# Will this change to a Trainium2 kernel pass its check?

The kernel runs 3 model parts in a row (switch, bloom560, glmedge) on the 8 cores of one Trainium2 chip. It is written with Tile and Bass and kept as a source tree under src/, which a build step joins into one file. The check builds it, runs it in the instruction-level simulator with the race detector on, and compares the outputs with a reference. The source before the change passes.

## The change

~~~diff
--- a/src/bloom560/prepare.py
+++ b/src/bloom560/prepare.py
@@ -24,6 +24,8 @@
         out = a.alibi2[:, h, :]
         last = g.affine_select(out=out, in_=out, pattern=[[-1, 1024]], compare_op=ALU.is_ge, fill=-BIG, base=896, channel_multiplier=1)
     pool(last)
+    for _ in range(4):
+        yield
     scaled = None
     for t in range(KIN + 1):
         if scaled is not None:
--- a/src/bloom560/sections.py
+++ b/src/bloom560/sections.py
@@ -37,9 +37,9 @@
         prepare.pad(k)
         warm(k, 3, 10)
         rest(k, "z2t")
-        load.load_up(k, (2, 3))
+        load.load_up(k, (1, 2, 3))
         load.load_row_biases(k)
-        load.load_down(k, range(4))
+        load.load_down(k, (0, 1))
         attention.attention(k)
 def project(k):
     nc = k.nc
@@ -51,6 +51,7 @@
     ):
         touch(k, pe="wo2 wu2_0 wu2_1 wu2_2 wu2_3 wd2_0 wd2_1", act="hid2", dve="z3 h3t")
         rest(k, "mix2")
+        load.load_down(k, (2, 3))
         glm_load.load_gate_up(k)
         outproj.begin(k)
         warm(k, 2, 4)
--- a/src/switch/sections.py
+++ b/src/switch/sections.py
@@ -91,8 +91,6 @@
         act="ps zeros junk_s rr h1",
         dve="ps gown mown rank sel pos16 selg gall mall sums mine owner split nrow nrowb cnt row16 val compact count comb expand h1 rr colv ba2 bx2",
     ):
-        rest(k, "mix1b")
-        bloom_load.load_qkv(k)
         masked = route.masks(k)
         outproj.begin(k)
         touch(k, pe="wo1", act="sent", dve="h1", bank=6, spare=5)
@@ -123,9 +121,10 @@
         warm(k, 6, 2)
         tail = k.pool(nc.gpsimd.memset(a.hid1[:, :, experts.SLOTS :], 0.0))
         rest(k, "sent")
+        bloom_load.load_qkv(k)
         got_down = load.load_expert(k, "down")
         bloom_load.load_out_projection(k)
-        bloom_load.load_up(k, (0, 1))
+        bloom_load.load_up(k, (0,))
         ready = experts.compaction(k)
         aside = chain(prepare.alongside(k), route.overflow(k))
         hid = experts.gate_up(k, ready, aside)
~~~

## Review

The diff moves load_qkv behind rest(k, "sent"), moves chunk 1 from one load_up call to the other, splits the load_down call in two, and adds four yields in prepare.py. One hunk is in src/switch/sections.py. Which statements stand between the old and the new place of bloom_load.load_qkv, and what do the section's tile lists name?

~~~text
$ cat -n src/switch/sections.py | sed -n '75,150p'
75	        queries = qkv.queries(k, 0, first_q, on_act=True)
76	        for b in range(3):
77	            x.out(1, b)
78	        second_k = qkv.project(k, qkv.K, 1, x)
79	        k.pool.wait(nc.vector, first)
80	        own = qkv.own(k, 0, queries)
81	        keys.append(qkv.keys(k, 1, second_k, on_act=True))
82	        for ticket in got_b:
83	            nc.vector.wait_ge(*ticket)
84	        k.pool.wait(nc.tensor, got_w[qkv.V])
85	        attention.Attention(k, x, ones, {0: [*keys, (k.dve, own)]}, late).run()
86	def dispatch(k):
87	    a = k.a
88	    with section(
89	        k, "switch_dispatch",
90	        pe="ps ident selg compact xo got1a got1b wo1 sel h1 zeros below mown owner mine ones split blocks nrowb six eight sloperow",
91	        act="ps zeros junk_s rr h1",
92	        dve="ps gown mown rank sel pos16 selg gall mall sums mine owner split nrow nrowb cnt row16 val compact count comb expand h1 rr colv ba2 bx2",
93	    ):
94	        rest(k, "mix1b")
95	        bloom_load.load_qkv(k)
96	        masked = route.masks(k)
97	        outproj.begin(k)
98	        touch(k, pe="wo1", act="sent", dve="h1", bank=6, spare=5)
99	        counted = route.count(k, masked)
100	        outproj.project_own(k, 0)
101	        route.sender(k, counted)
102	        outproj.project_own(k, 1)
103	        route.gated(k)
104	        ready = route.receiver(k)
105	        outproj.select(k, outproj.project_shared(k))
106	        finished(k, k.act, "sent")
107	        finished(k, k.dve, "sent")
108	        warm(k, 6, 2)
109	        rows = columns.turn_rest(k, a.bank(7)[:, 420:])
110	        route.turn(k, ready)
111	        columns.copy_rest(k, a.bank(7)[:, 420:], rows)
112	        warm(k, 6, 6)
113	def expert(k):
114	    nc, a = k.nc, k.a
115	    with section(
116	        k, "switch_experts",
117	        pe="ps sent_in compact hc w_e_gate w_e_up hid1 w_e_down expand eo zeros",
118	        act="ps zeros colv hc relu1 eo back wraw2 wqkv2",
119	        dve="ps colv cnt ncmax flag hc relu1 hid1 eo back alibi2 wqkv2 wext2",
120	        pool="hid1 alibi2",
121	    ):
122	        touch(k, pe="compact", act="hc relu1", dve="hid1", spare=5)
123	        warm(k, 6, 2)
124	        tail = k.pool(nc.gpsimd.memset(a.hid1[:, :, experts.SLOTS :], 0.0))
125	        rest(k, "sent")
126	        got_down = load.load_expert(k, "down")
127	        bloom_load.load_out_projection(k)
128	        bloom_load.load_up(k, (0, 1))
129	        ready = experts.compaction(k)
130	        aside = chain(prepare.alongside(k), route.overflow(k))
131	        hid = experts.gate_up(k, ready, aside)
132	        for _ in aside:
133	            pass
134	        experts.expand(k, hid, experts.down(k, hid, tail, got_down))
135	        warm(k, 2, 4)
~~~

Between the two places stand masks, outproj.begin, the select path and the section border at line 115; the diff also drops rest(k, "mix1b"). The hunks call load_qkv, load_up and load_down, which likely stand in bloom560's load module. Which tiles and stream do those loaders use?

~~~text
$ cat -n src/bloom560/load.py | sed -n '1,70p'
1	def load_qkv(k):
2	    st, a, ins = k.stream, k.a, k.ins
3	    for i, name in enumerate("qkv"):
4	        w = ins[f"bloom560_w_{name}"]
5	        st.load(a.wraw2, a.wraw2[:, i, :, :], w[0:768, :].rearrange("(p k) c -> p k c", p=128))
6	        st.load(a.wext2, a.wext2[0:42, i, :, :], w[768:1020, :].rearrange("(p k) c -> p k c", p=42))
7	        st.load(a.wext2, a.wext2[42:43, i, 0:4, :], w[1020:1024, :].rearrange("(p k) c -> p k c", p=1))
8	def load_out_projection(k):
9	    w = k.ins["bloom560_w_o"][:, :].rearrange("(k p) c -> p k c", p=128)
10	    for h in range(2):
11	        k.stream.load(k.a.wo2, k.a.wo2[:, 4 * h : 4 * h + 4, :], w[:, 4 * h : 4 * h + 4, :])
12	def load_up(k, chunks):
13	    w = k.ins["bloom560_w_up"][:, :].rearrange("(p c k) f -> c p k f", p=128, k=2)
14	    for c in chunks:
15	        tile = getattr(k.a, f"wu2_{c}")
16	        k.stream.load(tile, tile[:], w[c, :, :, :])
17	def load_down(k, chunks):
18	    w = k.ins["bloom560_w_down"][:, :].rearrange("(c p k) f -> c p k f", p=128, k=4)
19	    for c in chunks:
20	        tile = getattr(k.a, f"wd2_{c}")
21	        k.stream.load(tile, tile[:], w[c, :, :, :])
22	def load_row_biases(k):
23	    for i, name in enumerate(("b_o", "b_down")):
24	        k.stream.load(k.a.brow2, k.a.brow2[0:1, i, :], k.ins[f"bloom560_{name}"][:].unsqueeze(0))
~~~

Load_qkv at lines 1-7 fills wraw2 and wext2 on k.stream; load_out_projection, load_up and load_down fill wo2, wu2 and wd2 there too. Another hunk is in src/bloom560/prepare.py. How does the reader of wraw2 and wext2 wait there, and which yields pace it?

~~~text
$ cat -n src/bloom560/prepare.py | sed -n '1,70p'
1	from src.bloom560.config import BIG, KIN
2	from src.common import columns
3	from src.common.arena import BF
4	from src.common.kernel import ACTF, ALU
5	def zero(k):
6	    a, g = k.a, k.nc.gpsimd
7	    return k.pool(g.memset(a.wext2[:, :, 4:6, :], 0.0))
8	def pad(k):
9	    a, v = k.a, k.nc.vector
10	    k.act.wait(v, k.act.n)
11	    v.memset(a.qa2[64:128, :], 0.0)
12	    v.memset(a.qb2[0:64, :], 0.0)
13	    k.dve(v.memset(a.v2[:, :, :, 64:65], 1.0))
14	def alongside(k):
15	    a, g, v, s, pool, dve, act = k.a, k.nc.gpsimd, k.nc.vector, k.nc.scalar, k.pool, k.dve, k.act
16	    ints = a.alibi2[:, 1, :].bitcast(a.counti.dtype)
17	    pool.wait(v, pool(g.iota(ints, pattern=[[1, 1024]], base=-896, channel_multiplier=-1)))
18	    dve.wait(v, dve(v.tensor_scalar_mul(a.alibi2[:, 0, :], ints, columns.slope(a, 0))))
19	    yield
20	    scaled = dve(v.tensor_scalar_mul(a.alibi2[:, 1, :], ints, columns.slope(a, 1)))
21	    yield
22	    dve.wait(g, scaled)
23	    for h in range(2):
24	        out = a.alibi2[:, h, :]
25	        last = g.affine_select(out=out, in_=out, pattern=[[-1, 1024]], compare_op=ALU.is_ge, fill=-BIG, base=896, channel_multiplier=1)
26	    pool(last)
27	    scaled = None
28	    for t in range(KIN + 1):
29	        if scaled is not None:
30	            act.wait(v, scaled)
31	            out = a.wqkv2[0:43, t - 1, :, :]
32	            dve(v.scalar_tensor_tensor(out, a.wext2[0:43, :, t - 1, :], columns.ext(a, "bloom560_g_a", t - 1), out, op0=ALU.mult, op1=ALU.add))
33	        if t < KIN:
34	            scaled = act(s.activation(a.wqkv2[:, t, :, :], a.wraw2[:, :, t, :], ACTF.Copy, scale=columns.six(a, "bloom560_g_a", t)))
35	        yield
36	def bias_sums(k):
37	    nc, a = k.nc, k.a
38	    columns.turn(k, a.bank(7))
39	    for m in range(3):
40	        out = a.bank(5)[:, m : m + 1]
41	        for t in range(KIN):
42	            nc.tensor.matmul(out, a.wraw2[:, m, t, :], a.ba2[:, t : t + 1], start=t == 0, stop=False)
43	        for t in range(KIN):
44	            last = nc.tensor.matmul(out, a.wext2[0:43, m, t, :], a.bx2[0:43, t : t + 1], start=False, stop=t == KIN - 1)
45	    return k.pe(last)
46	def biases(k, summed):
47	    a, v, dve = k.a, k.nc.vector, k.dve
48	    k.pe.wait(v, summed)
49	    dve.wait(v, dve(v.tensor_copy(a.cols[:], a.bank(7).bitcast(BF)[:, 0 : columns.NT])))
50	    at = columns.AT["bloom560_b_q"]
51	    dve.wait(v, dve(v.tensor_tensor(a.bias2[:, 0:3], a.bank(5)[:, 0:3], a.cols[:, at : at + 3], op=ALU.add)))
52	    dve(v.tensor_scalar(a.bias2[:, 3:4], a.bias2[:, 0:1], 0.125, None, op0=ALU.mult))
~~~

The same load.py lines show each loader of that file going through k.stream, and rest(k, ...) is the call removed or moved past. Where are rest and the stream used across the tree?

~~~text
$ grep -rnE 'def rest|rest\(k|def stream|\.stream\b|class Stream|def finished|finished\(k|stream\.ready|mix1b|"sent"|mix2' src
src/bloom560/sections.py:6:from src.common.stream import rest
src/bloom560/sections.py:25:        finished(k, k.dve, "z2t")
src/bloom560/sections.py:31:        act="ps zeros bias2 qa2 vt2 v2 s2 negm2 p2 pt2 mix2",
src/bloom560/sections.py:32:        dve="ps bias2 qa2 qb2 k2 v2 alibi2 negm2 s2 pt2 rec2 nat2 mix2",
src/bloom560/sections.py:36:        touch(k, pe="wqkv2", act="qa2 vt2 v2 p2", dve="k2 qb2 s2 mix2")
src/bloom560/sections.py:39:        rest(k, "z2t")
src/bloom560/sections.py:53:        rest(k, "mix2")
src/bloom560/sections.py:61:        finished(k, k.act, "h3t")
src/bloom560/sections.py:62:        finished(k, k.dve, "h3t")
src/bloom560/sections.py:77:        finished(k, k.act, "ps", "hid2", "cols")
src/bloom560/sections.py:84:            finished(k, k.dve, f"pp_{half}")
src/bloom560/sections.py:86:                finished(k, k.dve, "ps")
src/bloom560/sections.py:103:        finished(k, k.act, "ps", "r3", "gate3")
src/bloom560/sections.py:104:        finished(k, k.dve, "ps", "junk3", "r3", "z4")
src/bloom560/sections.py:106:        finished(k, k.act, "w3u")
src/bloom560/plan.py:15:    **stack(A0 + 22_016, ("zall2_0", [8, 6, 64], BF), ("zall2_1", [8, 6, 64], BF), ("mix2", [8, 128], BF), ("got2", [8, 128], BF)),
src/bloom560/attention.py:38:        return spread(self.k.a.mix2[64 * (g % 2) : 64 * (g % 2) + 64, :, 64 * (g // 2) : 64 * (g // 2) + 64], i, n, turned)
src/bloom560/load.py:2:    st, a, ins = k.stream, k.a, k.ins
src/bloom560/load.py:11:        k.stream.load(k.a.wo2, k.a.wo2[:, 4 * h : 4 * h + 4, :], w[:, 4 * h : 4 * h + 4, :])
src/bloom560/load.py:16:        k.stream.load(tile, tile[:], w[c, :, :, :])
src/bloom560/load.py:21:        k.stream.load(tile, tile[:], w[c, :, :, :])
src/bloom560/load.py:24:        k.stream.load(k.a.brow2, k.a.brow2[0:1, i, :], k.ins[f"bloom560_{name}"][:].unsqueeze(0))
src/switch/sections.py:7:from src.common.stream import landed, rest
src/switch/sections.py:15:        act="ps x1all junk_s r1 colv h1t qf1 k1 v1 s1 negm1 p1 pt1 mix1b",
src/switch/sections.py:16:        dve="ps counti row16 colv x1all junk_v r1 h1t side k1 qf1 qa1 qb1 bias_a bias_b s1 negm1 pt1 rec1 nat1 mix1b",
src/switch/sections.py:50:        columns.load_rest(k)
src/switch/sections.py:94:        rest(k, "mix1b")
src/switch/sections.py:98:        touch(k, pe="wo1", act="sent", dve="h1", bank=6, spare=5)
src/switch/sections.py:106:        finished(k, k.act, "sent")
src/switch/sections.py:107:        finished(k, k.dve, "sent")
src/switch/sections.py:109:        rows = columns.turn_rest(k, a.bank(7)[:, 420:])
src/switch/sections.py:111:        columns.copy_rest(k, a.bank(7)[:, 420:], rows)
src/switch/sections.py:125:        rest(k, "sent")
src/switch/route.py:6:    g, st, a = k.ins["switch_gates"], k.stream, k.a
src/switch/front.py:11:    return dict.fromkeys(range(first, first + n), k.stream.load(k.a.x1all, k.a.x1all[:, first : first + n, :], x[:, i : i + n, :]))
src/switch/plan.py:16:    **stack(A0 + 22_016, ("mix1b", [8, 64], BF)),
src/switch/plan.py:26:        ("h1", [768], BF), ("sent", [2, 768], BF), ("hc", [6, SLOTS], BF), ("hid1", [12, 192], BF), ("eo", [2, 768], BF),
src/switch/attention.py:39:            finished(k, k.act, "mix1a")
src/switch/attention.py:40:            finished(k, k.dve, "mix1a")
src/switch/attention.py:50:        return spread(a.mix1a[0:64, :, 64 * g : 64 * g + 64] if g < 2 else a.mix1b[64:128, :, :], i, n, turned)
(75 lines in all)
~~~

Prepare.py lines 33-34 read wraw2 and line 32 wext2 with no wait of their own on the loads; sections.py line 6 takes rest from src.common.stream. How do the functions of src/common/stream.py start a load and order it, line by line?

~~~text
$ grep -rnE '.*' src/common/stream.py
1:RING = 12
2:class Stream:
3:    def __init__(self, tc):
4:        self.queue = tc.nc.sync
5:        self.ring = [tc.alloc_semaphore(f"load{i}") for i in range(RING)]
6:        self.next, self.counts, self.done = 0, [0] * RING, {}
7:    def reset(self):
8:        self.counts, self.done = [0] * RING, {}
9:    def load(self, tensor, out, in_):
10:        i = self.next
11:        self.next = (i + 1) % RING
12:        sem = self.ring[i]
13:        if self.counts[i]:
14:            self.queue.wait_ge(sem, self.counts[i])
15:        self.queue.dma_start(out=out, in_=in_).then_inc(sem, 16)
16:        self.counts[i] += 16
17:        self.done.setdefault((sem, self.counts[i]), []).append(tensor[:])
18:        return sem, self.counts[i]
19:def bunch(k, loads):
20:    for _, out, in_ in loads:
21:        k.nc.scalar.dma_start(out=out, in_=in_).then_inc(k.bunch, 16)
22:    ticket = k.bunch, 16 * len(loads)
23:    k.stream.done.setdefault(ticket, []).extend(tensor[:] for tensor, _, _ in loads)
24:    return ticket
25:def landed(engine, *tickets):
26:    for sem, count in tickets:
27:        engine.wait_ge(sem, count)
28:def rest(k, name):
29:    k.stream.load(getattr(k.a, name), k.a.first_column(name)[64:65, :], k.ins["bloom560_b_o"][0:1].unsqueeze(0))
~~~

Stream.load returns a ticket nobody in load_qkv keeps, records it in done (line 17), and waits for a reused ring semaphore (lines 13-14); rest itself is a DMA into the named tile (line 29). Who reads stream.done, and how do section and finished, used in both sections files, turn it into waits?

~~~text
$ grep -rnE '.*' src/common/order.py
1:from contextlib import contextmanager
2:class Counter:
3:    def __init__(self, tc, name, engine):
4:        self.sem, self.engine, self.n = tc.alloc_semaphore(name), engine, 0
5:        self.seen = {}
6:    def __call__(self, ins, by=1):
7:        ins.then_inc(self.sem, by)
8:        self.n += by
9:        return self.n
10:    def wait(self, engine, tick):
11:        if tick > self.seen.get(engine, 0):
12:            engine.wait_ge(self.sem, tick)
13:            self.seen[engine] = tick
14:    def reset(self):
15:        self.n, self.seen = 0, {}
16:def finished(k, counter, *names):
17:    k.early.setdefault((counter.sem, counter.n), []).extend(getattr(k.a, x)[:] for x in names)
18:@contextmanager
19:def section(k, name, **uses):
20:    counters = dict(pe=k.pe, act=k.act, dve=k.dve, pool=k.pool)
21:    for c in counters.values():
22:        c.reset()
23:    k.stream.reset()
24:    k.early, done = {}, {}
25:    with k.tc.tile_critical(name=name, done=done):
26:        yield
27:        for which, names in uses.items():
28:            c = counters[which]
29:            assert c.n, (name, which)
30:            done.setdefault((c.sem, c.n), []).extend(getattr(k.a, x)[:] for x in names.split())
31:        for key, tensors in (*k.early.items(), *k.stream.done.items()):
32:            done.setdefault(key, []).extend(tensors)
~~~

Section (lines 19-32) opens k.tc.tile_critical with the dict done and adds the entries of stream.done to it after the body. Hazards: load_qkv may race alongside's reads inside switch_experts; wext2 zeroing order; ring waits against moved loads; bytes shared by the moved tiles. Where does lib/concourse say how tile_critical orders instructions within its block?

~~~text
$ grep -rnE 'tile_critical|in_critical|inside a critical|same critical|critical_done|_critical\b' lib/concourse
(library or docs, not printed)
~~~

The grep pointed to lib/concourse/tile_rust.pyi, whose line 849 declares tile_critical; the listed lines did not yet tell how instructions inside one block are ordered. What does that declaration say of order within the block and of done?

~~~text
$ cat -n lib/concourse/tile_rust.pyi | sed -n '849,920p'
(library or docs, not printed)
~~~

Lines 849-855 give the signature of tile_critical with its done table and say nothing of order inside the block. The docs may state it: do the pages on Tile say who orders instructions inside a tile_critical block?

~~~text
$ grep -rnE tile_critical docs
(library or docs, not printed)
~~~

The docs grep points to docs/trainium-docs/programming-models/02-tile.md, line 118: the body of such a block gets no waits from Tile between its instructions. So a wait in the block itself must cover load_qkv. Where in src/switch/experts.py do the generator aside advance and engines wait for loads?

~~~text
$ grep -rnE '.*' src/switch/experts.py
1:from src.common.columns import six
2:from src.common.kernel import ACTF, ALU, chain
3:from src.switch.config import FT, KT, SLOTS
4:from src.switch.outproj import WIDE
5:def compaction(k):
6:    nc, a, pe = k.nc, k.a, k.pe
7:    ticks = []
8:    for bank, tiles in ((2, (0, 1)), (3, (2, 3)), (4, (4,)), (7, (5,))):
9:        outs = {t: a.bank(bank)[:, 256 * (t % 2) : 256 * (t % 2) + SLOTS] for t in tiles}
10:        for t in tiles:
11:            last = chain(nc, outs[t], ((a.sent_in[:, h, t::KT], a.compact[:, h, 0:SLOTS]) for h in range(2)))
12:        on_act = bank in (2, 4)
13:        eng, c = (nc.scalar, k.act) if on_act else (nc.vector, k.dve)
14:        pe.wait(eng, pe(last))
15:        for t in tiles:
16:            scale = six(a, "switch_g_m", t)
17:            ins = nc.scalar.activation(a.hc[:, t, :], outs[t], ACTF.Copy, scale=scale) if on_act else nc.vector.tensor_scalar_mul(a.hc[:, t, :], outs[t], scale)
18:            ticks.append((c, c(ins)))
19:    return ticks
20:def gate_up(k, ready, aside):
21:    nc, a, pe, dve, v, s = k.nc, k.a, k.pe, k.dve, k.nc.vector, k.nc.scalar
22:    ticks = []
23:    def arriving():
24:        for t, (c, tick) in enumerate(ready):
25:            c.wait(nc.tensor, tick)
26:            yield a.w_e_gate[:, t, 0::FT], a.hc[:, t, :]
27:    for m in range(FT):
28:        out, cols = a.bank((6, 5, 4, 7)[m % 4]), slice(m, None, FT)
29:        if m >= 4:
30:            dve.wait(nc.tensor, ticks[m - 4])
31:        if m:
32:            chain(nc, out[:, 0:SLOTS], ((a.w_e_gate[:, t, cols], a.hc[:, t, :]) for t in range(KT)))
33:        else:
34:            for t, (w, x) in enumerate(arriving()):
35:                nc.tensor.matmul(out[:, 0:SLOTS], w, x, start=t == 0, stop=t == KT - 1)
36:        tick = pe(chain(nc, out[:, 256 : 256 + SLOTS], ((a.w_e_up[:, t, cols], a.hc[:, t, :]) for t in range(KT))))
37:        pe.wait(s, tick)
38:        if m >= 2:
39:            dve.wait(s, ticks[m - 2])
40:        k.act.wait(v, k.act(s.activation(a.relu1[:, m % 2, :], out[:, 0:SLOTS], ACTF.Relu)))
(78 lines in all)
~~~

Lines 5-40 show ACT waiting on PE and DVE counters and no wait on a load ticket there; where gate_up advances aside comes after line 40. Do lines 41-78 advance aside ahead of a wait on got_down, and does any load ticket guard ACT or DVE before alongside's reads?

~~~text
$ cat -n src/switch/experts.py | sed -n '41,78p'
41	        ticks.append(dve(v.tensor_tensor(a.hid1[:, m, 0:SLOTS], a.relu1[:, m % 2, :], out[:, 256 : 256 + SLOTS], op=ALU.mult)))
42	        next(aside, None)
43	    return ticks
44	def down(k, hid, zeros, got):
45	    nc, a, pe = k.nc, k.a, k.pe
46	    k.pool.wait(nc.tensor, zeros)
47	    done = []
48	    for (lo, hi), low, high in zip(WIDE, (2, 3), (4, 7)):
49	        first, second = a.bank(low)[:, 0 : hi - lo], a.bank(high)[:, 0 : hi - lo]
50	        for m in range(FT):
51	            k.dve.wait(nc.tensor, hid[m])
52	            if lo == 0 and m % 4 == 0:
53	                nc.tensor.wait_ge(*got[m // 4])
54	            last = nc.tensor.matmul(first, a.hid1[:, m, 0:128], a.w_e_down[:, m, lo:hi], start=m == 0, stop=m == FT - 1)
55	        pe.wait(nc.scalar, pe(last))
56	        done.append((k.act, k.act(nc.scalar.copy(a.eo[:, 0, lo:hi], first))))
57	        for m in range(FT):
58	            part = second[64 * (m % 2) : 64 * (m % 2) + 64, :]
59	            last = nc.tensor.matmul(part, a.hid1[:, m, 128:192], a.w_e_down[:, m, lo:hi], start=m < 2, stop=m >= FT - 2)
60	        pe.wait(nc.vector, pe(last))
61	        done.append((k.dve, k.dve(nc.vector.tensor_copy(a.eo[:, 1, lo:hi], second))))
62	    return done
63	def expand(k, hid, done):
64	    nc, a, pe, dve = k.nc, k.a, k.pe, k.dve
65	    dve.wait(nc.tensor, hid[FT - 1])
66	    for (lo, hi), ready, banks in zip(WIDE, (done[:2], done[2:]), ((5, 6), (3, 3))):
67	        for c, tick in ready:
68	            c.wait(nc.tensor, tick)
69	        for h in range(2):
70	            out = a.bank(banks[h])[:, (hi - lo) * h * (lo > 0) : (hi - lo) * (h * (lo > 0) + 1)]
71	            last = chain(nc, out, ((a.expand[:, s, h, :], a.eo[:, s, lo:hi]) for s in range(2)))
72	            if lo == 0:
73	                eng, c, copy = (nc.vector, dve, nc.vector.tensor_copy) if h else (nc.scalar, k.act, nc.scalar.copy)
74	                pe.wait(eng, pe(last))
75	                c(copy(a.back[:, h, lo:hi], out))
76	        if lo:
77	            pe.wait(nc.scalar, pe(last))
78	            k.act(nc.scalar.copy(a.back[:, :, lo:hi], a.bank(3).rearrange("p (h f) -> p h f", h=2)))
~~~

Lines 41-78 answer it: line 42 advances aside inside gate_up, and PE first waits on got_down at line 53, in down, after the aside is drained. Which wait_ge and landed calls in all of src/ could make ACT or DVE wait for load_qkv?

~~~text
$ grep -rnE 'wait_ge|landed\(|load_qkv|def touch|prepare\.(zero|alongside|bias_sums)' src
src/bloom560/sections.py:23:        summed = prepare.bias_sums(k)
src/bloom560/load.py:1:def load_qkv(k):
src/switch/experts.py:53:                nc.tensor.wait_ge(*got[m // 4])
src/switch/sections.py:37:        nc.tensor.wait_ge(*got_s)
src/switch/sections.py:73:        prepare.zero(k)
src/switch/sections.py:83:            nc.vector.wait_ge(*ticket)
src/switch/sections.py:95:        bloom_load.load_qkv(k)
src/switch/sections.py:130:        aside = chain(prepare.alongside(k), route.overflow(k))
src/switch/front.py:21:        eng.wait_ge(*self.got[i])
src/switch/qkv.py:16:        g.wait_ge(*got[m])
src/common/warm.py:6:def touch(k, pe="", act="", dve="", bank=7, spare=6):
src/common/stream.py:14:            self.queue.wait_ge(sem, self.counts[i])
src/common/stream.py:25:def landed(engine, *tickets):
src/common/stream.py:27:        engine.wait_ge(sem, count)
src/common/order.py:12:            engine.wait_ge(self.sem, tick)
src/common/kernel.py:19:        engine.wait_ge(*ticket)
~~~

The list of wait_ge in src/ has experts.py:53 on PE after the aside, counters at order.py:12, and ring waits at stream.py:14; kernel.py:19 takes a ticket and was not read. Load_qkv keeps no ticket, so no read line orders its DMAs before alongside's ACT and DVE reads. Does the check report that race?

## Verdict

1. The change moves load_qkv from switch_dispatch into switch_experts, after rest(k, "sent"), delays alongside by four yields, and moves up and down loads between sections.
2. Before, the DMAs into wraw2 and wext2 belonged to an earlier section; order.py:31-32 gave their tickets to Tile through done, and switch_experts names wraw2 under act and wext2 under dve, so Tile likely ordered the readers after the loads.
3. Now loads and readers share one tile_critical body. The Tile page says that Tile adds no waits between instructions of such a body. ACT reads wraw2 at prepare.py:34 with no wait; DVE reads wext2 at line 32; its wait in that loop (line 30) is on ACT's counter.
4. load.py:2-7 drops the tickets. In gate_up ACT and DVE wait on PE, DVE and ACT counters (experts.py:37-40). PE waits on got_down at line 53, in down, after sections.py:132 has drained the aside. The ring wait at stream.py:14 holds only the sync queue. kernel.py:19 was not read, but no ticket of load_qkv is passed on.
5. The four yields give time, not order. The data has likely landed by then, so a race weighs more than an unwritten read.
6. Other hazards: zeroing of wext2 stays at sections.py:73, in an earlier place. Placement of the moved tiles, the dropped rest on mix1b, and the order of wu2_1, wd2_2 and wd2_3 against their readers were not read and stay open, with less weight. The result is likely a data race.

Forecast: data race.

## The check

~~~text
tile_stack_switch_bloom560_glmedge.py: 40 modules, 1849 lines
E   concourse.bass_interp.WorkerRaceCondition: Worker process crashed during simulation: 1 (exit code 1), 2 (exit code 1), 3 (exit code 1), 4 (exit code 1), 5 (exit code 1), 6 (exit code 1), 7 (exit code 1), 8 (exit code 1)
E   Worker 1 raised bass_rust.RaceCondition: Single-core race (core 0)
E   READ(timed_kernel/wraw2_188) without proper synchronization with prior op WRITE(timed_kernel/wraw2_188) that updates load6 to 48, but this READ only waited on load6 >= 32. The prior op is SDMA packets on HWDGE queue of SP (qSPDynamicHW) engines 0,1,2,3,4,5,6,7,8,9,10,11,12,13,14,15 (#30 on engine 0).
E   Prior Instruction I-1254 :  SP DMACopy wait:S[load6]>=32 out=[dt.bfloat16@timed_kernel/wraw2_188_set:[[2304, 128], [1, 768]]] in=[dt.bfloat16@bloom560_w_q_set:[[768, 128], [1, 768]]] queue=qSPDynamicHW mode=Copy oob_is_err=True cce_op=AluOpType.bypass single_packet=False ant_dge_precooked=True  update:S[load6]+=16 layer=timed_kernel
E   Current Instruction I-1433 : ACT Activation out=[dt.bfloat16@timed_kernel/wqkv2_189_set:[[2304, 128], [1, 384]]] in=[dt.bfloat16@timed_kernel/wraw2_188_set:[[2304, 128], [768, 3], [1, 128]], 0, dt.float32@timed_kernel/colv_219_set:[[70, 128], [1, 1]], 0] func=ActivationFunctionType.Copy  update:S[act]++1 layer=timed_kernel
E   Prior WRITE AP: PhysicalAccessPattern(ap=[[2304, 128], [1, 768]], offset=0, dtype=dt.bfloat16, dynamic_ap_info=None, memref='timed_kernel/wraw2_188', memsetref='timed_kernel/wraw2_188_set', shape_register=None, bass_ap=None)
E   Current READ AP: PhysicalAccessPattern(ap=[[2304, 128], [768, 3], [1, 128]], offset=0, dtype=dt.bfloat16, dynamic_ap_info=None, memref='timed_kernel/wraw2_188', memsetref='timed_kernel/wraw2_188_set', shape_register=None, bass_ap=None)
E   Shadow view of prior WRITE:644
E   Shadow view of current READ:807
E   Prior Instruction Traceback:
E     File "test_sim_stack_switch_bloom560_glmedge.py", line 1161, in test_tile_stack_switch_bloom560_glmedge
E       _rtest()
E     File "test_sim_stack_switch_bloom560_glmedge.py", line 867, in test_tile_stack_switch_bloom560_glmedge
E       _ret = tile_stack_switch_bloom560_glmedge_kernel(tc, ins, outs)
E     File "src/main.py:32, in tile_stack_switch_bloom560_glmedge_kernel
E       schedule__run(k)
E     File "src/schedule.py:17, in schedule__run
E       switch_sections__expert(k)
E     File "src/switch/sections.py:124, in switch_sections__expert
E       bloom560_load__load_qkv(k)
E     File "src/bloom560/load.py:5, in bloom560_load__load_qkv
E       st.load(a.wraw2, a.wraw2[:, i, :, :], w[0:768, :].rearrange("(p k) c -> p k c", p=128))
E     File "src/common/stream.py:15, in load
E       self.queue.dma_start(out=out, in_=in_).then_inc(sem, 16)
E   Current Instruction Traceback:
E     File "test_sim_stack_switch_bloom560_glmedge.py", line 1161, in test_tile_stack_switch_bloom560_glmedge
E       _rtest()
E     File "test_sim_stack_switch_bloom560_glmedge.py", line 867, in test_tile_stack_switch_bloom560_glmedge
E       _ret = tile_stack_switch_bloom560_glmedge_kernel(tc, ins, outs)
E     File "src/main.py:32, in tile_stack_switch_bloom560_glmedge_kernel
E       schedule__run(k)
E     File "src/schedule.py:17, in schedule__run
E       switch_sections__expert(k)
E     File "src/switch/sections.py:130, in switch_sections__expert
E       hid = switch_experts__gate_up(k, ready, aside)
E     File "src/switch/experts.py:42, in switch_experts__gate_up
E       next(aside, None)
E     File "src/bloom560/prepare.py:36, in bloom560_prepare__alongside
E       scaled = act(s.activation(a.wqkv2[:, t, :, :], a.wraw2[:, :, t, :], common_kernel__ACTF.Copy, scale=common_columns__six(a, "bloom560_g_a", t)))
E   caused by RuntimeError: in instruction I-1433: OpDebugInfo(OpDebugInfoData { op_name: None, tensorizer_id: None, filename: Some("tile_stack_switch_bloom560_glmedge.py"), lineno: Some(852), bass_funcname: Some("bloom560_prepare__alongside"), kernel_name: Some("test_tile_stack_switch_bloom560_glmedge:timed_kernel"), 
E   (The other workers' errors are in this exception's `raised`, and on stderr.)
1 failed
~~~

## Finding the cause

The check answers: RaceCondition, ACT at prepare.py's activation reads wraw2 against the SP DMA of load_qkv in load.py:5, both inside expert.

~~~text
$ cat -n docs/trainium-docs/programming-models/02-tile.md | sed -n '114,175p'
(library or docs, not printed)
~~~

Lines 147-169 answer it for a section with done: Tile holds back an instruction of the body for work from before the section on that instruction's tensors; tensors that alloc_sbuf_tensor_at put on shared bytes under different names are ordered at the body's edges; the listed values start from the entry; between the instructions of one body the kernel sets the order. So a moved load could also alias a tile used in its new section. Where does src/bloom560/plan.py place wraw2, wext2, wu2 and wd2?

~~~text
$ grep -rnE '.*' src/bloom560/plan.py
1:from src.common.arena import A0, BF, F32, W0, WO2, WQ2, WU2, stack
2:PLAN = {
3:    **{f"wu2_{c}": (WU2 + at, [2, 2048], BF) for c, at in enumerate((0, 8192, 24_576, 32_768))},
4:    **{f"wd2_{c}": (at, [4, 1024], BF) for c, at in enumerate((WU2 + 40_960, WU2 + 49_152, W0, W0 + 8192))},
5:    **stack(WO2, ("wo2", [8, 1024], BF)),
6:    **stack(WQ2, ("wraw2", [3, 6, 128], BF), ("wqkv2", [6, 3, 128], BF), end=A0),
7:    **stack(WU2 + 16_384, ("wext2", [3, 6, 128], BF), end=WU2 + 21_504),
8:    **stack(W0 + 40_960, ("s2", [2, 1024], F32), ("p2", [2, 1024], BF), ("pt2", [2, 1024], BF), end=W0 + 57_344),
9:    **stack(W0 + 57_344, ("alibi2", [2, 1024], F32), end=WU2),
10:    **stack(
11:        A0,
12:        ("y0b", [768], BF), ("z2", [768], BF), ("z2t", [2, 6, 64], BF), ("qa2", [1024], BF), ("qb2", [1024], BF), ("k2", [1024], BF),
13:        ("vt2", [1024], BF), ("v2", [8, 2, 65], BF), ("nat2", [4, 64], BF), end=A0 + 22_016,
14:    ),
15:    **stack(A0 + 22_016, ("zall2_0", [8, 6, 64], BF), ("zall2_1", [8, 6, 64], BF), ("mix2", [8, 128], BF), ("got2", [8, 128], BF)),
16:    **stack(A0 + 4608, ("h3p", [8, 128], BF), ("pp_0", [512], BF), ("pp_1", [512], BF), ("pr_0", [512], BF), ("pr_1", [512], BF), end=A0 + 22_016),
17:    **stack(A0 + 22_016, ("hid2", [32, 128], BF), ("h3t", [8, 128], BF), ("z3", [1024], BF)),
18:    **stack(A0 + 38_944, ("y1b_0", [512], BF), ("y1b_1", [512], BF), ("brow2", [2, 1024], BF), end=A0 + 45_088),
19:    **stack(
20:        A0 + 47_136,
21:        ("colv", [70], F32), ("ba2", [6], BF), ("bx2", [6], BF), ("negm2", [16], F32), ("rec2", [8], F32), ("bias2", [4], F32), ("st2", [4, 6], F32), ("mv2", [2], F32), ("shift2", [1], F32), end=A0 + 48_160,
22:    ),
23:}
~~~

Which offsets does src/switch/plan.py give to hid1, hc, eo, w_e_gate, w_e_up, w_e_down and back?

~~~text
$ grep -rnE '.*' src/switch/plan.py
1:from src.common.arena import A0, BF, F32, I32, W0, WU2, stack
2:from src.switch.config import SLOTS
3:E0 = W0
4:N0 = WU2 + 37_376
5:PLAN = {
6:    **stack(E0, ("w_e_gate", [6, 1536], BF), ("w_e_up", [6, 1536], BF), ("w_e_down", [12, 768], BF), end=WU2),
7:    **stack(N0, ("w_raw", [3, 6, 192], BF), ("six", [1032], BF), ("eight", [1024], BF), end=N0 + 11_520),
8:    **stack(N0 + 11_520, ("wo1", [8, 768], BF), end=WU2 + 65_536),
9:    **stack(WU2 + 28_672, ("xo", [768], BF)),
10:    **stack(WU2 + 30_720, ("bias_a", [1920], BF), ("bias_b", [1408], BF), end=N0),
11:    **stack(A0, ("x1all", [8, 768], BF), ("h1t", [6, 1024], BF)),
12:    **stack(A0, ("s1", [2, 1024], F32), ("p1", [2, 1024], BF), ("nat1", [4, 64], BF)),
13:    **stack(WU2 + 24_576, ("pt1", [2, 1024], BF)),
14:    **stack(A0 + 45_088, ("qf1", [1024], BF), end=A0 + 48_160),
15:    **stack(A0 + 24_576, ("qa1", [1024], BF), ("k1", [1024], BF), ("v1", [8, 2, 65], BF), ("qb1", [512], BF), ("mix1a", [8, 128], BF), ("got1a", [8, 128], BF)),
16:    **stack(A0 + 22_016, ("mix1b", [8, 64], BF)),
17:    **stack(A0 + 42_016, ("got1b", [8, 64], BF)),
18:    **stack(
19:        A0 + 35_872,
20:        ("sel", [2, 128], BF), ("comb", [2, 128], BF), ("compact", [2, 256], BF), ("expand", [2, 2, 128], BF),
21:        ("sent_in", [2, 768], BF), ("back_in", [2, 768], BF),
22:    ),
23:    **stack(WU2 + 21_504, ("junk_v", [768], BF), ("junk_s", [768], BF)),
24:    **stack(
25:        A0,
26:        ("h1", [768], BF), ("sent", [2, 768], BF), ("hc", [6, SLOTS], BF), ("hid1", [12, 192], BF), ("eo", [2, 768], BF),
27:        ("back", [2, 768], BF), ("relu1", [2, SLOTS], F32), end=A0 + 22_016,
28:    ),
29:    **stack(
30:        A0 + 48_160,
31:        ("r1", [8], F32), ("negm1", [12], F32), ("rec1", [4], F32), ("rr", [2], F32), end=A0 + 48_640,
32:    ),
33:}
34:FALLBACK = stack(
35:    A0 + 18_912,
36:    ("ft", [6, 128], BF), ("facc", [768], F32), ("fw", [2, 6, 128], BF), ("fd", [768], BF), ("frelu", [128], F32),
37:    ("fhid", [128], BF), ("fgate", [1], F32), ("fterm", [2, 768], BF), end=A0 + 35_872,
38:)
39:ROUTE = stack(
40:    WU2 + 61_184,
(47 lines in all)
~~~

The moved loads wu2_1, wd2_2 and wd2_3 have readers in later bloom560 sections. In which section does src/bloom560/sections.py load each of them?

~~~text
$ grep -rnE '.*' src/bloom560/sections.py
1:from src.bloom560 import attention, front, load, mlp, outproj, prepare
2:from src.bloom560.config import FT
3:from src.common.kernel import ACTF
4:from src.common.norm import LN_EXP
5:from src.common.order import finished, section
6:from src.common.stream import rest
7:from src.common.warm import touch, warm
8:from src.glmedge import front as glm_front
9:from src.glmedge import load as glm_load
10:from src.glmedge import mlp as glm_mlp
11:from src.switch import combine
12:def begin(k):
13:    with section(
14:        k, "bloom_norm",
15:        pe="ps comb back_in ident z2 zeros vrows vquads wraw2 ba2 wext2 bx2",
16:        act="ps zeros y0b mv2 z2t",
17:        dve="ps y0b st2 mv2 z2 cols bias2",
18:    ):
19:        touch(k, pe="comb", act="z2t", dve="y0b z2")
20:        k.act.wait(k.nc.scalar, k.act(k.nc.scalar.activation(k.a.y0b[:, 767:768], k.a.zeros[:, 0:1], ACTF.Copy)))
21:        warm(k, 4, 2)
22:        ticks = combine.combine(k)
23:        summed = prepare.bias_sums(k)
24:        front.norm(k, *ticks)
25:        finished(k, k.dve, "z2t")
26:        prepare.biases(k, summed)
27:def attend(k):
28:    with section(
29:        k, "bloom_attention",
30:        pe="ps ident wqkv2 zall2_0 zall2_1 vt2 qa2 qb2 k2 p2 pt2 v2 nat2 zeros",
31:        act="ps zeros bias2 qa2 vt2 v2 s2 negm2 p2 pt2 mix2",
32:        dve="ps bias2 qa2 qb2 k2 v2 alibi2 negm2 s2 pt2 rec2 nat2 mix2",
33:        pool="strip3",
34:    ):
35:        glm_front.constants(k)
36:        touch(k, pe="wqkv2", act="qa2 vt2 v2 p2", dve="k2 qb2 s2 mix2")
37:        prepare.pad(k)
38:        warm(k, 3, 10)
39:        rest(k, "z2t")
40:        load.load_up(k, (1, 2, 3))
(108 lines in all)
~~~

The listings place wext2 within WU2+16,384 to WU2+21,504 and the switch expert weights within W0 to WU2, so those ranges do not meet. Which section reads wu2_1, wd2_2 and wd2_3, and is any read in the section that loads it?

~~~text
$ cat -n src/bloom560/sections.py | sed -n '40,90p'
40	        load.load_up(k, (1, 2, 3))
41	        load.load_row_biases(k)
42	        load.load_down(k, (0, 1))
43	        attention.attention(k)
44	def project(k):
45	    nc = k.nc
46	    with section(
47	        k, "bloom_outproj",
48	        pe="ps zeros ones brow2 ident y0b got2 wo2 z3 hid2 wu2_0 wu2_1 wu2_2 wu2_3 wd2_0 wd2_1",
49	        act="ps zeros mv2 shift2 z3 colv hid2 cols",
50	        dve="ps st2 mv2 shift2 z3 colv own3 strip3",
51	    ):
52	        touch(k, pe="wo2 wu2_0 wu2_1 wu2_2 wu2_3 wd2_0 wd2_1", act="hid2", dve="z3 h3t")
53	        rest(k, "mix2")
54	        load.load_down(k, (2, 3))
55	        glm_load.load_gate_up(k)
56	        outproj.begin(k)
57	        warm(k, 2, 4)
58	        ticks = outproj.project(k)
59	        k.pe.wait(nc.sync, ticks[-1])
60	        glm_load.load_down(k)
61	        ready = outproj.norm(k, ticks)
62	        finished(k, k.act, "h3t")
63	        finished(k, k.dve, "h3t")
64	        glm_front.own_rows(k)
65	        gelu = mlp.up(k, 0, ready)
66	        for lo, _ in outproj.HALVES:
67	            outproj.row_bias(k, 1, lo)
68	        mlp.down(k, 0, 0, range(8), gelu)
69	def neighbour(k):
70	    nc = k.nc
71	    with section(
72	        k, "bloom_neighbour",
73	        pe="ps h3p hid2 wu2_0 wu2_1 wu2_2 wu2_3 wd2_0 wd2_1 wd2_2 wd2_3",
74	        act="colv w3g",
75	        dve="colv w3g",
76	    ):
77	        gelu = mlp.up(k, 1)
78	        finished(k, k.act, "ps", "hid2", "cols")
79	        nc.scalar.preload_act_table_set(LN_EXP)
80	        gate = glm_mlp.Fold(k, k.a.w3g)
81	        gate.multiply()
82	        gate.add(range(2))
83	        for half, tiles in enumerate((range(2, 5), range(5, 8))):
84	            mlp.round_partial(k, half, mlp.down(k, 1, half, range(FT), gelu, start=True, stop=True))
85	            finished(k, k.dve, f"pp_{half}")
86	            if half:
87	                finished(k, k.dve, "ps")
88	            gate.add(tiles)
89	        mlp.down(k, 0, 0, range(8, FT))
90	def feed(k):
~~~

The lines show wd2_2 and wd2_3 named for PE in bloom_neighbour while bloom_outproj loads them, and mlp.down there runs range(8) at line 68. Does src/bloom560/mlp.py take range(8) from wd2_0 and wd2_1, leaving no unguarded read of the moved loads?

~~~text
$ grep -rnE 'wd2_|wu2_|def (up|down)|^FT|FT =' src/bloom560
src/bloom560/config.py:2:KT, KIN, FT = D // 128, DIN // 128, F // 128
src/bloom560/sections.py:48:        pe="ps zeros ones brow2 ident y0b got2 wo2 z3 hid2 wu2_0 wu2_1 wu2_2 wu2_3 wd2_0 wd2_1",
src/bloom560/sections.py:52:        touch(k, pe="wo2 wu2_0 wu2_1 wu2_2 wu2_3 wd2_0 wd2_1", act="hid2", dve="z3 h3t")
src/bloom560/sections.py:73:        pe="ps h3p hid2 wu2_0 wu2_1 wu2_2 wu2_3 wd2_0 wd2_1 wd2_2 wd2_3",
src/bloom560/sections.py:93:        pe="ps zeros ident hid2 pr_0 pr_1 wd2_0 wd2_1 wd2_2 wd2_3",
src/bloom560/mlp.py:6:def up(k, side, ready=None):
src/bloom560/mlp.py:18:            w = getattr(a, f"wu2_{t // 2}")
src/bloom560/mlp.py:25:def down(k, side, half, tiles, ticks=None, start=False, stop=False):
src/bloom560/mlp.py:31:        w = getattr(a, f"wd2_{m // 4}")
src/bloom560/plan.py:3:    **{f"wu2_{c}": (WU2 + at, [2, 2048], BF) for c, at in enumerate((0, 8192, 24_576, 32_768))},
src/bloom560/plan.py:4:    **{f"wd2_{c}": (at, [4, 1024], BF) for c, at in enumerate((WU2 + 40_960, WU2 + 49_152, W0, W0 + 8192))},
src/bloom560/load.py:15:        tile = getattr(k.a, f"wu2_{c}")
src/bloom560/load.py:20:        tile = getattr(k.a, f"wd2_{c}")
~~~

Yes: mlp.py:31 picks wd2 by m // 4, so range(8) reads wd2_0 and wd2_1, and bloom_outproj's PE list names no other wd2; those moved loads cross a section border before use. The open cause is load_qkv's dropped tickets. Does the check pass once ACT and DVE wait on them?

The message names the ACT activation in alongside that reads wraw2 and the SP DMA of load.py:5 that writes it: the DMA raises load6 to 48, while ACT is known to have waited only for 32. The change put load_qkv at src/switch/sections.py:124, in the section whose aside reads the result. Before, the load stood in switch_dispatch, and order.py:31-32 listed its tickets with their tiles in done; by the Tile page, later code that depends on the section's use of a listed tile then waits for the listed value. Tile adds no waits between instructions of one body. load.py:2-7 discards the tickets, and the four yields added to prepare.py only delay the reader. wext2, read by DVE in the same loop, is likely exposed in the same way. The cure returns the nine tickets and lets ACT and DVE wait for them behind the yields.

~~~diff
--- a/src/bloom560/load.py
+++ b/src/bloom560/load.py
@@ -1,10 +1,12 @@
 def load_qkv(k):
     st, a, ins = k.stream, k.a, k.ins
+    got = []
     for i, name in enumerate("qkv"):
         w = ins[f"bloom560_w_{name}"]
-        st.load(a.wraw2, a.wraw2[:, i, :, :], w[0:768, :].rearrange("(p k) c -> p k c", p=128))
-        st.load(a.wext2, a.wext2[0:42, i, :, :], w[768:1020, :].rearrange("(p k) c -> p k c", p=42))
-        st.load(a.wext2, a.wext2[42:43, i, 0:4, :], w[1020:1024, :].rearrange("(p k) c -> p k c", p=1))
+        got.append(st.load(a.wraw2, a.wraw2[:, i, :, :], w[0:768, :].rearrange("(p k) c -> p k c", p=128)))
+        got.append(st.load(a.wext2, a.wext2[0:42, i, :, :], w[768:1020, :].rearrange("(p k) c -> p k c", p=42)))
+        got.append(st.load(a.wext2, a.wext2[42:43, i, 0:4, :], w[1020:1024, :].rearrange("(p k) c -> p k c", p=1)))
+    return got
 def load_out_projection(k):
     w = k.ins["bloom560_w_o"][:, :].rearrange("(k p) c -> p k c", p=128)
     for h in range(2):
--- a/src/bloom560/prepare.py
+++ b/src/bloom560/prepare.py
@@ -2,6 +2,7 @@
 from src.common import columns
 from src.common.arena import BF
 from src.common.kernel import ACTF, ALU
+from src.common.stream import landed
 def zero(k):
     a, g = k.a, k.nc.gpsimd
     return k.pool(g.memset(a.wext2[:, :, 4:6, :], 0.0))
@@ -11,7 +12,7 @@
     v.memset(a.qa2[64:128, :], 0.0)
     v.memset(a.qb2[0:64, :], 0.0)
     k.dve(v.memset(a.v2[:, :, :, 64:65], 1.0))
-def alongside(k):
+def alongside(k, got):
     a, g, v, s, pool, dve, act = k.a, k.nc.gpsimd, k.nc.vector, k.nc.scalar, k.pool, k.dve, k.act
     ints = a.alibi2[:, 1, :].bitcast(a.counti.dtype)
     pool.wait(v, pool(g.iota(ints, pattern=[[1, 1024]], base=-896, channel_multiplier=-1)))
@@ -26,6 +27,8 @@
     pool(last)
     for _ in range(4):
         yield
+    landed(s, *got)
+    landed(v, *got)
     scaled = None
     for t in range(KIN + 1):
         if scaled is not None:
--- a/src/switch/sections.py
+++ b/src/switch/sections.py
@@ -121,12 +121,12 @@
         warm(k, 6, 2)
         tail = k.pool(nc.gpsimd.memset(a.hid1[:, :, experts.SLOTS :], 0.0))
         rest(k, "sent")
-        bloom_load.load_qkv(k)
+        got_qkv = bloom_load.load_qkv(k)
         got_down = load.load_expert(k, "down")
         bloom_load.load_out_projection(k)
         bloom_load.load_up(k, (0,))
         ready = experts.compaction(k)
-        aside = chain(prepare.alongside(k), route.overflow(k))
+        aside = chain(prepare.alongside(k, got_qkv), route.overflow(k))
         hid = experts.gate_up(k, ready, aside)
         for _ in aside:
             pass
~~~

The race on wraw2 should go, and wext2 should be ordered for DVE as well. The nine tickets are waited for after the loads are issued, so no cycle is expected. The check likely passes; a leftover hazard elsewhere in the moved loads would be the likely reason if it does not.

~~~text
tile_stack_switch_bloom560_glmedge.py: 40 modules, 1854 lines
Relative error of output 0 in the simulator: 4.141e-03
Relative error of output 1 in the simulator: 6.897e-03
Relative error of output 2 in the simulator: 8.034e-03
1 passed
~~~

The fix was run again with one part left out at a time (lines of the changed kernel):
- src/bloom560/load.py:3: needed; without it: E   NameError: name 'got' is not defined
- src/bloom560/load.py:5: needed; without it: E   TypeError: Value after * must be an iterable, not NoneType
- src/bloom560/prepare.py:5: needed; without it: E   NameError: name 'landed' is not defined
- src/bloom560/prepare.py:14: needed; without it: E   TypeError: bloom560_prepare__alongside() takes 1 positional argument but 2 were given
- src/bloom560/prepare.py:29: needed; without it: E   concourse.bass_interp.WorkerRaceCondition: Worker process crashed during simulation: 1 (exit code 1), 2 (exit code 1), 3 (exit code 1), 4 (exit code 1), 5 (exit code 1), 6 (exit code 1), 7 (exit c
- src/switch/sections.py:124: needed; without it: E   NameError: name 'got_qkv' is not defined
- src/switch/sections.py:129: needed; without it: E   TypeError: bloom560_prepare__alongside() missing 1 required positional argument: 'got'

## Why

The change starts `load_qkv` in `switch_experts` (`src/switch/sections.py`), the section in which `alongside` reads `wraw2` and `wext2`; before, it stood in `switch_dispatch`. `docs/trainium-docs/programming-models/02-tile.md` says that Tile adds no waits between the instructions of a `tile_critical` body, and `load_qkv` kept no ticket from `Stream.load`. The changed kernel raised RaceCondition: ACT's read of `wraw2` had waited only for `load6` at 32, while the SP DMA raises it to 48. With the two `landed` lines the check passed; the rerun that left out the part at `prepare.py:29`, where they go in, crashed with WorkerRaceCondition. The runs do not isolate whether `wext2` raced, or whether DVE's own wait was needed. Here, loading and reading `wraw2` in one section without a ticket wait raced, while loading it in the earlier section, or waiting on the tickets, passed.

Read before the verdict: src/switch/sections.py:75-150, src/bloom560/load.py:1-70, src/bloom560/prepare.py:1-70, lib/concourse/tile_rust.pyi:849-920, src/switch/experts.py:41-78.
